# Will this change to a Trainium2 kernel pass its check?

The kernel runs 3 model parts in a row (pe, gru, lumina) on the 8 cores of one Trainium2 chip. It is written with Tile and Bass and kept as a source tree under src/, which a build step joins into one file. The check builds it, runs it in the instruction-level simulator with the race detector on, and compares the outputs with a reference. The source before the change passes.

## The change

~~~diff
--- a/src/pe/first.py
+++ b/src/pe/first.py
@@ -51,8 +51,9 @@
     def product(self, n, which, line=None):
         for part in project.product(self.k, self.p, n, which, line):
             part()
+    def turn_values(self, n, at, free):
+        project.turn_values(self.k, self.p, n, at, free)
     def values(self, n, line):
-        project.turn_values(self.k, self.p, n, (self.k.act, self.tables[2]))
         project.values(self.k, self.p, n, line)
     def spread(self, *which):
         sb, c = self.k.sb, CHUNKS[LOCAL]
@@ -87,10 +88,10 @@
         k.pool.chain(k.nc.gpsimd.memset(k.sb.pe_xo[rows, 1], 0.0))
     f.sums(0, 0, 1)
     f.root(0)
+    f.sums(1, 0)
+    f.scale(0)
     warm(k, project.BANK_SPARE, 3)
     f.early()
-    f.sums(1, 0)
-    f.scale(0)
     f.turn(0)
     f.sums(1, 1)
     f.root(1)
@@ -123,40 +124,49 @@
     f.summed(0, K, k.act)
     f.summed(0, Q, k.dve)
     f.table(1)
+    warm(k, project.BANK_SPARE, 8)
     f.ready(1)
     f.product(1, K)
     f.product(1, Q)
     f.angled(1, K)
     f.summed(1, K, k.act)
+    f.ready(2)
+    f.product(2, K)
     f.angled(1, Q)
-    f.product(1, V, k.dve)
-    f.summed(1, Q, k.dve)
+    f.summed(1, Q, k.act)
+    f.angled(2, K)
     f.blank(8, 9)
     consts.load_minus(k, loads.minus)
     vectors.load_late(k, loads.late)
-    f.ready(2)
-    f.product(2, K)
     p = f.p
+    part = project.product(k, p, 1, V, k.dve, 4)
+    part[0]()
+    part[1]()
+    f.summed(2, K, k.act)
+    s = attention.begin(k, p, f.n)
+    for i in (2, 3):
+        s.early(k, 1)
+        part[i]()
     calls = lambda which, bank, free: project.product(k, p, 2, which, None, 4, bank, free)
     part = calls(Q, project.BANKS_PRODUCT[V], lambda: p.raw[1, V])
-    s = attention.begin(k, p, f.n)
+    f.turn_values(0, 0, (k.act, f.tables[2]))
     for i in range(2):
         s.early(k, 1)
         part[i]()
-    f.angled(2, K)
-    part[2]()
-    part[3]()
-    f.summed(2, K, k.act)
-    loads.minus.done(k.pe)
-    s.early(k, 2)
+    f.turn_values(1, 256, (k.act, f.tables[2]))
     f.values(0, k.act)
     f.values(1, k.act)
-    f.angled(2, Q)
+    loads.minus.done(k.pe)
     def queries():
         k.pe.after(*p.values[2])
         f.summed(2, Q, k.act, project.BANK_SPARE)
-    p.beside = (*calls(V, project.BANK_SPARE, lambda: p.values[1]), lambda: None)
-    p.late = (lambda: f.values(2, k.act), lambda: None, queries)
+    def last_values():
+        f.angled(2, Q)
+        f.turn_values(2, 0, p.values[1])
+        f.values(2, k.act)
+    part = (*part[2:], *calls(V, project.BANK_SPARE, lambda: p.values[1]))
+    p.beside = (part[0], lambda: [part[1](), part[2]()], part[3], part[4], part[5])
+    p.late = (lambda: None, last_values, lambda: None, queries)
     p.vectors = f.vectors
     return p, s
 
--- a/src/pe/project.py
+++ b/src/pe/project.py
@@ -74,21 +74,20 @@
     outs = [(slice(64 * h, 64 * h + 64), dst[0:64, h, t0 : t0 + cols], line) for h in range(2)]
     bank = BANKS_TURN[which] if bank is None else bank
     s.turns[n, which] = rope.add(k, s.read[n, which][1], bank, cols, sb.pe_t1[:, which, 0:cols], sb.pe_t2[:, which, 0:cols], outs)
-def turn_values(k, s, n, free):
-    _, _, _, cols, _, _ = CHUNKS[ORDER[n]]
-    ps = k.sb.bank_bf(BANK_SPARE)[:, 0:cols]
+def turn_values(k, s, n, at, free):
+    cols = CHUNKS[ORDER[n]][3]
+    ps = k.sb.bank_bf(BANK_SPARE)[:, at : at + cols]
     k.pe.after(*free)
     k.pe.after(*s.raw[n, V])
-    k.pe.after(*s.values.get(n - 1, (k.act, 0)))
-    for at in range(0, cols, P):
-        inst = k.nc.tensor.transpose(ps[:, at : at + P], raw(k, n, V)[:, at : at + P], k.sb.k_ident[:, :])
-    s.turned[n] = k.pe.mark(inst)
-    s.read[n, V] = k.pe, s.turned[n]
+    for t in range(0, cols, P):
+        inst = k.nc.tensor.transpose(ps[:, t : t + P], raw(k, n, V)[:, t : t + P], k.sb.k_ident[:, :])
+    s.turned[n] = ps, k.pe.mark(inst)
+    s.read[n, V] = k.pe, k.pe.n
 def values(k, s, n, line):
     _, _, t0, cols, _, _ = CHUNKS[ORDER[n]]
-    tiles = slice(t0 // P, (t0 + cols) // P)
-    src = k.sb.bank_bf(BANK_SPARE)[:, 0:cols].rearrange("p (t h e) -> p t h e", h=2, e=64)
+    tiles, (ps, mark) = slice(t0 // P, (t0 + cols) // P), s.turned[n]
+    src = ps.rearrange("p (t h e) -> p t h e", h=2, e=64)
     dst = k.sb.pe_va[:, tiles].rearrange("p t (q e) -> p t q e", e=64)[:, :, 0:4:3]
-    line.after(k.pe, s.turned[n])
+    line.after(k.pe, mark)
     s.values[n] = line, line.mark((k.nc.scalar.copy if line is k.act else k.nc.vector.tensor_copy)(dst, src))
 
~~~

## Review

The diff moves the value turns, the sums and scale calls and the query and value products within src/pe/first.py. This look reads that file around its first hunk. Which lines hold the waits of the methods involved?

~~~text
$ cat -n src/pe/first.py | sed -n '1,80p'
1	from src.common import banks, consts, rope, tables, vectors
2	from src.common.warm import warm
3	from src.lumina import mod
4	from src.pe import attention, norm, project
5	from src.pe.config import CHUNKS, GATHERED, LOCAL, ORDER, by_block
6	from src.pe.project import K, Q, V
7	IDLE = (4, 2, 1)
8	BANKS_TILE = banks.of("tile")[:2], banks.of("tile")[2:3], banks.of("tile")[3:]
9	def blank(k, i):
10	    sb, j, h = k.sb, i // 2 % 2, i % 2
11	    cols = slice(640 * j, 640 * j + 640)
12	    part, value = ((sb.pe_qa[64:128, h, cols], 0.0), (sb.pe_ka[64:128, h, cols], 1.0), (sb.pe_va[:, 5 * h : 5 * h + 5, 64:192], 1.0))[i // 4]
13	    k.pool.after(k.pool, k.pool.n)
14	    return k.pool.chain(k.nc.gpsimd.memset(part, value))
15	def gathered(table, cols):
16	    src, out = cols.rearrange("p (t i c h) -> p i c h t", t=8, i=8, c=8), []
17	    for i in GATHERED:
18	        first, blocks, at, n, _, _ = CHUNKS[i]
19	        dst = table[:, at : at + n].rearrange("p (c i h t) -> p i c h t", c=8, i=blocks, t=8)
20	        out.append((dst, src[:, first : first + blocks]))
21	    return out
22	class First:
23	    def __init__(self, k, loads):
24	        self.k, self.loads, self.n, self.p = k, loads, norm.Norm(), project.Chunks()
25	        self.angles, self.fold, self.make, self.tables = rope.Tables(k.sb.pe_angx, project.BANK_SPARE), project.Fold(), {}, {}
26	    def sums(self, t, *halves):
27	        norm.sums(self.k, self.n, t, self.loads.x[t], halves)
28	    def root(self, t):
29	        norm.root(self.k, self.n, t)
30	    def blank(self, *parts):
31	        for i in parts:
32	            self.p.blank = blank(self.k, i)
33	    def scale(self, t):
34	        norm.scale(self.k, self.n, t)
35	    def turn(self, t):
36	        norm.turn(self.k, self.n, t, BANKS_TILE[t], project.BANK_SPARE, IDLE[t])
37	    def send(self):
38	        norm.send(self.k, self.n, BANKS_TILE[norm.OWN])
39	    def keep(self, t):
40	        norm.keep(self.k, self.n, t, BANKS_TILE[t])
41	    def early(self):
42	        self.vector = vectors.turn_early(self.k, self.loads.early, project.BANKS_PRODUCT[V])
43	    def bias(self):
44	        project.fold_bias(self.k, self.fold, self.loads.qkv, self.vector)
45	    def gain(self):
46	        project.fold_gain(self.k, self.fold, self.vector)
47	    def ready(self, n):
48	        for pair in self.fold.scaled:
49	            self.k.pe.after(*pair)
50	        norm.ready(self.k, self.n, self.k.pe, ORDER[n])
51	    def product(self, n, which, line=None):
52	        for part in project.product(self.k, self.p, n, which, line):
53	            part()
54	    def values(self, n, line):
55	        project.turn_values(self.k, self.p, n, (self.k.act, self.tables[2]))
56	        project.values(self.k, self.p, n, line)
57	    def spread(self, *which):
58	        sb, c = self.k.sb, CHUNKS[LOCAL]
59	        tables = (sb.pe_cosT, sb.pe_sinT)
60	        self.loads.angles.done(self.k.pool)
61	        if which:
62	            jobs = [(sb.pe_angn[:, a], lambda cols, a=a: gathered(tables[a], cols)) for a in which]
63	        else:
64	            jobs = [(sb.pe_angn2[:, a], lambda cols, a=a: [(by_block(tables[a], c), cols.rearrange("p (i c b) -> p i c b", c=8, b=16))]) for a in range(2)]
65	        self.make[which] = self.angles.spread(self.k, jobs)
66	    def table(self, *which):
67	        mark = self.make[which]()
68	        for n in (1, 2) if which else (0,):
69	            self.tables[n] = mark
70	    def angled(self, n, which):
71	        project.angled(self.k, self.p, n, self.tables[n], which)
72	    def summed(self, n, which, line, bank=None):
73	        project.summed(self.k, self.p, n, which, line, bank)
74	    def vectors(self):
75	        k = self.k
76	        self.p.turns[2, Q].hold(k.pe)
77	        k.cols = vectors.turn(k, self.loads.late, project.BANK_SPARE)
78	    def condition(self):
79	        k = self.k
80	        k.pe.after(k.dve, self.vector)
~~~

The old values method turns into BANK_SPARE after the mark tables[2] and then copies; rope.Tables is also given BANK_SPARE. This look follows the main routine around the diff's second and third hunks. What exactly precedes each moved call, and which readers and writers of BANK_SPARE stand around the warm call?

~~~text
$ cat -n src/pe/first.py | sed -n '80,159p'
80	        k.pe.after(k.dve, self.vector)
81	        k.silu = mod.condition(k, self.loads.cond, project.BANKS_PRODUCT[V])
82	        tables.use(k, tables.ATTENTION)
83	def run(k, loads):
84	    f = First(k, loads)
85	    loads.consts.done(k.pe)
86	    for rows in (slice(32, 64), slice(64, 128)):
87	        k.pool.chain(k.nc.gpsimd.memset(k.sb.pe_xo[rows, 1], 0.0))
88	    f.sums(0, 0, 1)
89	    f.root(0)
90	    warm(k, project.BANK_SPARE, 3)
91	    f.early()
92	    f.sums(1, 0)
93	    f.scale(0)
94	    f.turn(0)
95	    f.sums(1, 1)
96	    f.root(1)
97	    f.send()
98	    f.sums(2, 0, 1)
99	    f.root(2)
100	    f.condition()
101	    f.scale(1)
102	    f.turn(1)
103	    f.keep(1)
104	    f.scale(2)
105	    f.turn(2)
106	    f.keep(2)
107	    f.bias()
108	    f.gain()
109	    f.blank(0, 1)
110	    f.spread()
111	    warm(k, project.BANK_SPARE, 3)
112	    f.table()
113	    f.spread(0)
114	    f.ready(0)
115	    f.product(0, K)
116	    f.product(0, Q)
117	    f.angled(0, K)
118	    f.table(0)
119	    f.product(0, V, k.dve)
120	    f.angled(0, Q)
121	    f.spread(1)
122	    f.blank(2, 3, 4, 5, 6, 7)
123	    f.summed(0, K, k.act)
124	    f.summed(0, Q, k.dve)
125	    f.table(1)
126	    f.ready(1)
127	    f.product(1, K)
128	    f.product(1, Q)
129	    f.angled(1, K)
130	    f.summed(1, K, k.act)
131	    f.angled(1, Q)
132	    f.product(1, V, k.dve)
133	    f.summed(1, Q, k.dve)
134	    f.blank(8, 9)
135	    consts.load_minus(k, loads.minus)
136	    vectors.load_late(k, loads.late)
137	    f.ready(2)
138	    f.product(2, K)
139	    p = f.p
140	    calls = lambda which, bank, free: project.product(k, p, 2, which, None, 4, bank, free)
141	    part = calls(Q, project.BANKS_PRODUCT[V], lambda: p.raw[1, V])
142	    s = attention.begin(k, p, f.n)
143	    for i in range(2):
144	        s.early(k, 1)
145	        part[i]()
146	    f.angled(2, K)
147	    part[2]()
148	    part[3]()
149	    f.summed(2, K, k.act)
150	    loads.minus.done(k.pe)
151	    s.early(k, 2)
152	    f.values(0, k.act)
153	    f.values(1, k.act)
154	    f.angled(2, Q)
155	    def queries():
156	        k.pe.after(*p.values[2])
157	        f.summed(2, Q, k.act, project.BANK_SPARE)
158	    p.beside = (*calls(V, project.BANK_SPARE, lambda: p.values[1]), lambda: None)
159	    p.late = (lambda: f.values(2, k.act), lambda: None, queries)
~~~

The diff replaces turn_values and values in src/pe/project.py and uses product, raw, read, turned and values records from it. This look reads that file. Which banks do K, Q, V and BANK_SPARE name, and which waits do product, angled and summed place?

~~~text
$ cat -n src/pe/project.py | sed -n '1,80p'
1	from src.common import banks, rope
2	from src.common.names import ACT, P
3	from src.pe import norm
4	from src.pe.config import CHUNKS, KC, ORDER
5	Q, K, V = range(3)
6	BANKS_PRODUCT, BANKS_TURN, BANK_SPARE = [banks.of(n) for n in ("q", "k", "v")], banks.of("pair"), banks.of("spare")
7	BY_ACT = (0, 1)
8	class Fold:
9	    scaled, columns = (), 0
10	def fold_bias(k, f, weights, early):
11	    nc, sb = k.nc, k.sb
12	    weights.done(k.pe)
13	    k.pe.after(k.dve, early)
14	    ps = sb.bank(BANKS_PRODUCT[Q])
15	    for i in range(3):
16	        for c in range(KC):
17	            nc.tensor.matmul(ps[:, i : i + 1], lhsT=sb.w_qkv[:, i, c], rhs=sb.v_ba[:, c : c + 1], start=(c == 0), stop=False)
18	        inst = nc.tensor.matmul(ps[:, i : i + 1], lhsT=sb.v_bqkv[:, i], rhs=sb.k_ones[0:1, 0:1], start=False, stop=True)
19	    f.columns = k.pe.mark(inst)
20	def fold_gain(k, f, early):
21	    nc, sb = k.nc, k.sb
22	    for line in (k.act, k.dve):
23	        line.after(k.pe, f.columns)
24	        line.after(k.dve, early)
25	    nc.vector.tensor_copy(sb.v_cqk[:, :], sb.bank(BANKS_PRODUCT[Q])[:, 0:3])
26	    for c in range(KC):
27	        w, gain = sb.w_qkv[:, :, c], sb.v_gaf[:, c : c + 1]
28	        if c in BY_ACT:
29	            by_act = nc.scalar.activation(out=w, in_=w, func=ACT.Copy, scale=gain)
30	        else:
31	            by_dve = nc.vector.tensor_scalar_mul(w, w, gain)
32	    f.scaled = (k.act, k.act.mark(by_act)), (k.dve, k.dve.mark(by_dve))
33	class Chunks:
34	    def __init__(self):
35	        self.raw, self.read, self.turns, self.turned, self.values = {}, {}, {}, {}, {}
36	def raw(k, n, which):
37	    cols = CHUNKS[ORDER[n]][3]
38	    return (k.sb.pe_vb[:, n % 2] if which == V else k.sb.pe_qb[:, n % 2, which])[:, 0:cols]
39	def product(k, s, n, which, line=None, parts=1, bank=None, free=None):
40	    nc, sb, i, each = k.nc, k.sb, ORDER[n], KC // parts
41	    ps = sb.bank(BANKS_PRODUCT[which] if bank is None else bank)[:, 0 : CHUNKS[i][3]]
42	    def part(first):
43	        if n and not first:
44	            k.pe.after(*(free() if free else s.raw[n - 1, which]))
45	        for c in range(first, first + each):
46	            inst = nc.tensor.matmul(ps, lhsT=sb.w_qkv[:, which, c], rhs=norm.columns(k, i, c), start=(c == 0), stop=(c == KC - 1))
47	        if first + each == KC:
48	            out(inst)
49	    def out(inst):
50	        copier, dst, bias = line or k.act, raw(k, n, which), sb.v_cqk[:, which : which + 1]
51	        copier.after(k.pe, k.pe.mark(inst))
52	        copier.after(*s.read.get((n - 2, which), (k.act, 0)))
53	        if copier is k.act:
54	            inst = nc.scalar.activation(out=dst, in_=ps, func=ACT.Identity, bias=bias, scale=1.0)
55	        else:
56	            inst = nc.vector.tensor_scalar_add(dst, ps, bias)
57	        s.raw[n, which] = copier, copier.mark(inst)
58	    return [lambda at=at: part(at) for at in range(0, KC, each)]
59	def angled(k, s, n, tables, which):
60	    sb = k.sb
61	    _, _, t0, cols, _, _ = CHUNKS[ORDER[n]]
62	    before = s.turns.get((n - 1, which))
63	    k.dve.after(k.act, tables)
64	    s.read[n, which] = k.dve, rope.products(
65	        k, raw(k, n, which), s.raw[n, which], sb.pe_cosT[:, t0 : t0 + cols], sb.pe_sinT[:, t0 : t0 + cols],
66	        sb.pe_t1[:, which, 0:cols], sb.pe_t2[:, which, 0:cols], before.turned if before else None,
67	    )
68	def summed(k, s, n, which, line, bank=None):
69	    sb = k.sb
70	    _, _, t0, cols, _, _ = CHUNKS[ORDER[n]]
71	    dst, before = (sb.pe_qa, sb.pe_ka)[which], s.turns.get((n - 1, which))
72	    if before:
73	        before.hold(k.pe)
74	    outs = [(slice(64 * h, 64 * h + 64), dst[0:64, h, t0 : t0 + cols], line) for h in range(2)]
75	    bank = BANKS_TURN[which] if bank is None else bank
76	    s.turns[n, which] = rope.add(k, s.read[n, which][1], bank, cols, sb.pe_t1[:, which, 0:cols], sb.pe_t2[:, which, 0:cols], outs)
77	def turn_values(k, s, n, free):
78	    _, _, _, cols, _, _ = CHUNKS[ORDER[n]]
79	    ps = k.sb.bank_bf(BANK_SPARE)[:, 0:cols]
80	    k.pe.after(*free)
~~~

src/pe/first.py line 125 builds a table through rope.Tables, which was given BANK_SPARE, and the diff puts a warm call on BANK_SPARE right behind it; lines 39 to 57 of src/pe/project.py guard product banks by raw records. This look greps all source for warm, rope.Tables and the spare bank. Who else names the banks?

~~~text
$ grep -rnE 'def warm|warm\(|class Tables|def spread|banks\.of\(|BANK_SPARE|\.beside|\.late\b|p\.vectors|\.bank_bf\(|def hold' src
src/pe/first.py:8:BANKS_TILE = banks.of("tile")[:2], banks.of("tile")[2:3], banks.of("tile")[3:]
src/pe/first.py:25:        self.angles, self.fold, self.make, self.tables = rope.Tables(k.sb.pe_angx, project.BANK_SPARE), project.Fold(), {}, {}
src/pe/first.py:36:        norm.turn(self.k, self.n, t, BANKS_TILE[t], project.BANK_SPARE, IDLE[t])
src/pe/first.py:57:    def spread(self, *which):
src/pe/first.py:77:        k.cols = vectors.turn(k, self.loads.late, project.BANK_SPARE)
src/pe/first.py:90:    warm(k, project.BANK_SPARE, 3)
src/pe/first.py:111:    warm(k, project.BANK_SPARE, 3)
src/pe/first.py:136:    vectors.load_late(k, loads.late)
src/pe/first.py:157:        f.summed(2, Q, k.act, project.BANK_SPARE)
src/pe/first.py:158:    p.beside = (*calls(V, project.BANK_SPARE, lambda: p.values[1]), lambda: None)
src/pe/first.py:159:    p.late = (lambda: f.values(2, k.act), lambda: None, queries)
src/pe/first.py:160:    p.vectors = f.vectors
src/pe/norm.py:30:    warm(k, spare, idle)
src/pe/norm.py:39:    return [k.sb.bank_bf(bank)[:, 0 : each * P].rearrange("p (k t) -> p k t", k=each) for bank in banks]
src/pe/output.py:4:BANKS, BANK_B, BANKS_OWN, BANKS_NORM, BANKS_NORM_B = (banks.of(name) for name in ("wo", "wo_b", "own", "norm", "norm_b"))
src/pe/output.py:15:        ps = sb.bank_bf(BANKS_OWN[half])[:, 0 : 4 * OWN].rearrange("p (k t) -> p k t", k=4)
src/pe/output.py:77:    warm(3)
src/pe/output.py:79:    warm(5)
src/pe/layer.py:12:        self.early, self.late, self.consts, self.minus, self.qkv = (Batch(tc, n) for n in ("early", "late", "consts", "minus", "qkv"))
src/pe/layer.py:53:    h2 = output.run(k, own.mark, lambda count: warm(k, banks.of("warm_wo"), count))
src/pe/mlp.py:6:BANKS, BANKS_DOWN, BANK_LAST = banks.of("up"), banks.of("down"), banks.of("down_last")
src/pe/mlp.py:62:        self.a, self.b = k.sb.bank_bf(banks[0]), k.sb.bank_bf(banks[1])[0:32]
src/pe/mlp.py:77:    a, b, cols = sb.bank_bf(bank)[:, 0:P], sb.bank_bf(bank)[0:32, P : 2 * P], slice(m * P, (m + 1) * P)
src/pe/project.py:6:BANKS_PRODUCT, BANKS_TURN, BANK_SPARE = [banks.of(n) for n in ("q", "k", "v")], banks.of("pair"), banks.of("spare")
src/pe/project.py:79:    ps = k.sb.bank_bf(BANK_SPARE)[:, 0:cols]
src/pe/project.py:90:    src = k.sb.bank_bf(BANK_SPARE)[:, 0:cols].rearrange("p (t h e) -> p t h e", h=2, e=64)
src/pe/attention.py:5:BANKS_NARROW, BANKS_WIDE, BANKS_FIRST = banks.of("max")[:1], banks.of("max")[1:2], banks.of("max_first")[::2]
src/pe/attention.py:6:BANKS_SCORE, BANKS_OUT, BANKS_EARLY = banks.of("score"), banks.of("out"), banks.of("tile")[:2]
src/pe/attention.py:104:    for call in p.beside:
src/pe/attention.py:112:        if i < len(p.late):
src/pe/attention.py:113:            p.late[i]()
src/pe/attention.py:114:        if i == len(p.late):
src/pe/attention.py:115:            p.vectors()
src/gru/output.py:38:    ps = k.sb.bank_bf(bank)[0:n, 0 : KC * P]
src/gru/layer.py:24:    g, late = entry.g, output.Output(k, 2, 1, banks.of("late"))
src/gru/layer.py:27:        warm(k, banks.of("warm_gru"), 2)
src/gru/layer.py:37:        self.k, self.g, self.part = k, g, output.Output(k, 0, 2, (banks.of("early"),))
src/gru/layer.py:48:        return k.act, output.rows(k, k.sb.g_yT[:, :, :], (k.act, self.kept), banks.of("rows1_early"), k.sb.g_y1[:, 0], k.act)
src/gru/state.py:4:BANK_A, BANK_B = banks.of("state")
src/gru/steps.py:5:BANKS_RX, BANKS_Z, BANK_H = banks.of("gate_rx"), banks.of("gate_z"), banks.of("gate_h")
(65 lines in all)
~~~

The imports in lines 1 and 2 of src/pe/first.py name rope and warm from src/common, and the change passes through rope's tables, products, add and hold. This look reads src/common/rope.py. Which bytes of the given bank are written, who reads them, and when is the mark returned by table made?

~~~text
$ cat -n src/common/rope.py | sed -n '1,75p'
1	from src.common.names import P
2	class Tables:
3	    def __init__(self, wide, bank):
4	        self.wide, self.bank, self.turned, self.copied = wide, bank, 0, 0
5	    def spread(self, k, jobs):
6	        nc, at = k.nc, 0
7	        k.pool.after(k.pe, self.turned)
8	        for angles, _ in jobs:
9	            n = angles.shape[1]
10	            src = angles.unsqueeze(3).broadcast_to([P, n, 32, 2])
11	            for half in range(2):
12	                spread = k.pool.mark(nc.gpsimd.tensor_copy(self.wide[:, at : at + n, half], src))
13	            at += n
14	        return lambda: self.turn(k, jobs, spread)
15	    def turn(self, k, jobs, spread):
16	        nc, sb, at = k.nc, k.sb, 0
17	        k.pe.after(k.pool, spread)
18	        k.pe.after(k.act, self.copied)
19	        ps, todo = sb.bank_bf(self.bank), []
20	        for angles, copies in jobs:
21	            n = angles.shape[1]
22	            for t in range(at, at + n):
23	                src = self.wide[:, t].rearrange("p h i two -> p (h i two)")
24	                inst = nc.tensor.transpose(ps[:, t * P : (t + 1) * P], src, sb.k_ident[:, :])
25	            todo += copies(ps[:, at * P : (at + n) * P])
26	            at += n
27	        self.turned = k.pe.mark(inst)
28	        k.act.after(k.pe, self.turned)
29	        for dst, src in todo:
30	            self.copied = k.act.mark(nc.scalar.copy(dst, src))
31	        return self.copied
32	class Turn:
33	    def __init__(self, raw, turned, read):
34	        self.raw, self.turned, self.read = raw, turned, read
35	    def hold(self, line):
36	        for pair in self.read:
37	            line.after(*pair)
38	def products(k, raw, raw_mark, cos, sin, t1, t2, free):
39	    k.dve.after(*raw_mark)
40	    k.dve.after(k.pe, free)
41	    k.nc.vector.tensor_mul(t1, raw, cos)
42	    return k.dve.mark(k.nc.vector.tensor_mul(t2, raw, sin))
43	def add(k, mark, bank, n, t1, t2, outs):
44	    nc, sb = k.nc, k.sb
45	    ps = sb.bank(bank)[:, 0:n]
46	    k.pe.after(k.dve, mark)
47	    nc.tensor.matmul(ps, lhsT=sb.k_ident[:, :], rhs=t1, start=True, stop=False)
48	    turned = k.pe.mark(nc.tensor.matmul(ps, lhsT=sb.k_turn[:, :], rhs=t2, start=False, stop=True))
49	    read = []
50	    for rows, dst, line in outs:
51	        line.after(k.pe, turned)
52	        read.append((line, line.mark((nc.scalar.copy if line is k.act else nc.vector.tensor_copy)(dst, ps[rows]))))
53	    return Turn(mark, turned, read)
~~~

src/common/rope.py lines 24 to 31 show PE transposing the angles into the given bank and ACT copying them out, marked as copied, with PE waiting on that mark at line 18 in the next turn. Hazards: the added warm may overwrite BANK_SPARE before those copies; partial value turns share the bank; queries come later. Which instructions and waits does warm issue?

~~~text
$ cat -n src/common/warm.py | sed -n '1,20p'
1	def warm(k, bank, count):
2	    rhs = k.sb.k_mats[:, :, :].rearrange("p a b -> p (a b)")
3	    for _ in range(count):
4	        k.nc.tensor.matmul(k.sb.bank(bank), lhsT=k.sb.k_ident[:, :], rhs=rhs, start=True, stop=True)
~~~

rope.py line 31 returns the ACT mark of the last table copy, and lines 74 to 81 of src/pe/project.py make later bank users wait on marks. This look greps the bank map and the chunk shapes. How wide are the chunks?

~~~text
$ grep -rnE '"(spare|q|k|v|pair|tile|score|max|max_first|out|warm_wo)"|CHUNKS|ORDER =|LOCAL|GATHERED|def bank|psum|IDLE' src
src/pe/first.py:5:from src.pe.config import CHUNKS, GATHERED, LOCAL, ORDER, by_block
src/pe/first.py:7:IDLE = (4, 2, 1)
src/pe/first.py:8:BANKS_TILE = banks.of("tile")[:2], banks.of("tile")[2:3], banks.of("tile")[3:]
src/pe/first.py:17:    for i in GATHERED:
src/pe/first.py:18:        first, blocks, at, n, _, _ = CHUNKS[i]
src/pe/first.py:36:        norm.turn(self.k, self.n, t, BANKS_TILE[t], project.BANK_SPARE, IDLE[t])
src/pe/first.py:58:        sb, c = self.k.sb, CHUNKS[LOCAL]
src/pe/norm.py:4:from src.pe.config import CHUNKS, EPS, GATHERED, KC, LOCAL
src/pe/norm.py:49:    _, blocks, _, _, _, _ = CHUNKS[LOCAL]
src/pe/norm.py:54:    own, n = CHUNKS[i][5], CHUNKS[i][4]
src/pe/norm.py:55:    return k.sb.pe_hT[:, :, c, own : own + n] if i in GATHERED else k.sb.pe_hT2[:, c]
src/pe/norm.py:57:    if i in GATHERED:
src/pe/norm.py:59:    for t in () if i in GATHERED else LAST:
src/pe/config.py:8:CHUNKS = ((0, 4, 0, 512, 64, 0), (4, 4, 512, 512, 64, 64), (8, 2, 1024, 256, 32, 128))
src/pe/config.py:9:GATHERED, LOCAL = (0, 1), 2
src/pe/config.py:10:ORDER = (LOCAL, *GATHERED)
src/pe/layer.py:53:    h2 = output.run(k, own.mark, lambda count: warm(k, banks.of("warm_wo"), count))
src/pe/project.py:4:from src.pe.config import CHUNKS, KC, ORDER
src/pe/project.py:6:BANKS_PRODUCT, BANKS_TURN, BANK_SPARE = [banks.of(n) for n in ("q", "k", "v")], banks.of("pair"), banks.of("spare")
src/pe/project.py:37:    cols = CHUNKS[ORDER[n]][3]
src/pe/project.py:41:    ps = sb.bank(BANKS_PRODUCT[which] if bank is None else bank)[:, 0 : CHUNKS[i][3]]
src/pe/project.py:61:    _, _, t0, cols, _, _ = CHUNKS[ORDER[n]]
src/pe/project.py:70:    _, _, t0, cols, _, _ = CHUNKS[ORDER[n]]
src/pe/project.py:78:    _, _, _, cols, _, _ = CHUNKS[ORDER[n]]
src/pe/project.py:88:    _, _, t0, cols, _, _ = CHUNKS[ORDER[n]]
src/pe/attention.py:3:from src.pe.config import CHUNKS, ORDER, SCALE, TILES
src/pe/attention.py:5:BANKS_NARROW, BANKS_WIDE, BANKS_FIRST = banks.of("max")[:1], banks.of("max")[1:2], banks.of("max_first")[::2]
src/pe/attention.py:6:BANKS_SCORE, BANKS_OUT, BANKS_EARLY = banks.of("score"), banks.of("out"), banks.of("tile")[:2]
src/pe/attention.py:7:JOBS = [(j, h) for j in range(len(CHUNKS)) for h in range(2)]
src/pe/attention.py:32:    _, _, t0, n, _, _ = CHUNKS[j]
src/pe/attention.py:48:    tiles = 512 // CHUNKS[job[0]][3]
src/pe/attention.py:52:    _, _, t0, n, _, _ = CHUNKS[j]
src/pe/attention.py:61:    n = CHUNKS[j][3]
src/pe/attention.py:69:    n = CHUNKS[j][3]
src/pe/attention.py:77:    _, _, _, n, each, own = CHUNKS[j]
src/common/arena.py:27:        self._psum = nc.alloc_psum_tensor("psum_banks", [P, 8 * BANK], F32)
src/common/arena.py:30:        return [*(self._whole[n][tuple(slice(None) for _ in shapes[n])] for n in names), self._psum[:, :]]
src/common/arena.py:31:    def bank(self, first, count=1):
src/common/arena.py:32:        return self._psum[:, first * BANK : (first + count) * BANK]
src/common/arena.py:33:    def bank_bf(self, first, count=1):
(53 lines in all)
~~~

src/common/warm.py lines 3 and 4 show bare matmuls over the bank with no wait; ACT copies of table 1 (src/common/rope.py lines 28 to 30) precede the new one. The chunk widths are 256, 512, 512 in ORDER; bank numbers were not shown. This look asks how after, mark and chain make their waits.

~~~text
$ grep -rnE 'def (after|mark|chain|of|done|bank_bf)\b|class (Line|Arena|Engine|Queue)|wait_ge|then_inc|tile_critical|alloc_psum|spare|"pair"|pair=' src/common
src/common/arena.py:16:class Arena:
src/common/arena.py:27:        self._psum = nc.alloc_psum_tensor("psum_banks", [P, 8 * BANK], F32)
src/common/arena.py:33:    def bank_bf(self, first, count=1):
src/common/sections.py:9:    with k.tc.tile_critical(name=name, done=done):
src/common/sections.py:13:            line.e.nop().then_inc(fin, 1)
src/common/banks.py:6:    ("pair", (4, 5), "start", "qkv", ("tile",)),
src/common/banks.py:8:    ("spare", (7,), "start", "qkv", ()),
src/common/banks.py:65:def of(name):
src/common/lines.py:2:class Line:
src/common/lines.py:8:    def mark(self, inst):
src/common/lines.py:9:        inst.then_inc(self.sem, 1)
src/common/lines.py:12:    def chain(self, inst):
src/common/lines.py:16:    def after(self, line, value):
src/common/lines.py:18:            self.e.wait_ge(line.sem, value)
src/common/lines.py:24:        engine.dma_start(out=out, in_=in_).then_inc(self.sem, 16)
src/common/lines.py:27:    def done(self, line):
src/common/lines.py:29:            line.e.wait_ge(self.sem, self.n)
src/common/lines.py:34:            engine.dma_start(out=out, in_=by_rank[rank]).then_inc(batch.sem, 16)
src/common/stream.py:14:        self.sp.e.dma_start(out=out, in_=in_).then_inc(self.sems[lane], 16)
src/common/stream.py:33:            line.e.wait_ge(self.sems[lane], value)
src/common/results.py:20:        line.e.nop().then_inc(self.got, 1)
src/common/exchange.py:38:                    gpsimd.nop().then_inc(sem, value)
src/common/exchange.py:42:            line.e.wait_ge(sem, value)
src/common/exchange.py:49:                line.e.wait_ge(sem, count)
~~~

The earlier grep showed src/pe/attention.py lines 104 to 115 running beside, late and vectors; the diff lengthens late from three calls to four and keeps beside at five. This look opens that file, with the early method.

~~~text
$ cat -n src/pe/attention.py | sed -n '1,80p'
1	from src.common import banks, softmax
2	from src.common.names import AXIS, P
3	from src.pe.config import CHUNKS, ORDER, SCALE, TILES
4	PIECES = ((0, 512), (512, 768))
5	BANKS_NARROW, BANKS_WIDE, BANKS_FIRST = banks.of("max")[:1], banks.of("max")[1:2], banks.of("max_first")[::2]
6	BANKS_SCORE, BANKS_OUT, BANKS_EARLY = banks.of("score"), banks.of("out"), banks.of("tile")[:2]
7	JOBS = [(j, h) for j in range(len(CHUNKS)) for h in range(2)]
8	WAIT, SPARE = 0, 15
9	EARLY = 1
10	LATER = (1, 3)
11	class State:
12	    def __init__(self, k, p):
13	        self.p = p
14	        self.narrow, self.wide, self.wide_first = (softmax.Pass(slots) for slots in (BANKS_NARROW, BANKS_WIDE, BANKS_FIRST))
15	        self.score_ring, self.early_ring = softmax.Pass(BANKS_SCORE), softmax.Pass(BANKS_EARLY)
16	        self.rows, self.scored, self.weighed, self.inverse, self.divided = {}, {}, {}, {}, {}
17	        self.first, self.maxes, row = [], [], None
18	        for i, job in enumerate(JOBS):
19	            first, second, finish = max_units(k, self, job, i < EARLY)
20	            self.first += first if i < EARLY else []
21	            units = second if i < EARLY else [unit for pair in zip(first, second) for unit in pair]
22	            at = 0 if i == 1 else 2
23	            self.maxes += [*units[:at], *([row] if row else []), *units[at:]]
24	            row = finish
25	        self.maxes += [lambda: None, row]
26	    def early(self, k, count):
27	        for _ in range(count):
28	            self.first.pop(0)()
29	def max_units(k, s, job, early):
30	    sb, nc = k.sb, k.nc
31	    j, h = job
32	    _, _, t0, n, _, _ = CHUNKS[j]
33	    tiles = n // P
34	    m, marks = sb.pe_m1[:, h, 0:tiles], []
35	    def unit(t, i):
36	        k0, width = PIECES[i]
37	        if (t, i) == (0, 0):
38	            s.p.turns[ORDER.index(j), 0].hold(k.pe)
39	        ring = ((s.early_ring if early else s.narrow), (s.wide if s.score_ring.count else s.wide_first))[i]
40	        softmax.max_unit(k, ring, sb.pe_qa[:, h, t0 + t * P : t0 + (t + 1) * P], sb.pe_ka[:, h], k0, width, sb.pe_m2[:, h, t, i : i + 1])
41	        if (t, i) == (tiles - 1, 1):
42	            k.dve.after(*ring.read[ring.count - 1])
43	            marks.append(k.dve.mark(nc.vector.reduce_max(out=m, in_=sb.pe_m2[:, h, 0:tiles], axis=AXIS.X)))
44	    def finish():
45	        s.rows[job] = k.act, softmax.max_rows(k, m, marks[0], tiles, s.narrow, sb.pe_qa[64:65, h, t0 : t0 + n], k.act)
46	    return [lambda t=t: unit(t, 0) for t in range(tiles)], [lambda t=t: unit(t, 1) for t in range(tiles)], finish
47	def units_of(job):
48	    tiles = 512 // CHUNKS[job[0]][3]
49	    return [(job, t, tiles) for t in range(0, TILES, tiles)]
50	def score(k, s, job, t, tiles):
51	    sb, (j, h) = k.sb, job
52	    _, _, t0, n, _, _ = CHUNKS[j]
53	    probs = (sb.pe_PT0, sb.pe_PT1)[h]
54	    if t == 0:
55	        k.pe.after(*s.rows[job])
56	    free = (k.pe, s.weighed.get((j - 1, h, t + tiles - 1)))
57	    keys = [sb.pe_ka[:, h, u * P : (u + 1) * P] for u in range(t, t + tiles)]
58	    s.scored[job, t] = softmax.score_unit(k, s.score_ring, sb.pe_qa[:, h, t0 : t0 + n], keys, n, SCALE, probs[:, t : t + tiles, 0:n], free)
59	def value(k, s, job, t, tiles):
60	    sb, (j, h) = k.sb, job
61	    n = CHUNKS[j][3]
62	    probs = (sb.pe_PT0, sb.pe_PT1)[h]
63	    if t == 0:
64	        k.pe.after(k.dve, s.divided.get((j - 1, h)))
65	    for u in range(t, t + tiles):
66	        s.weighed[j, h, u] = softmax.value_unit(k, sb.bank(BANKS_OUT[h])[:, 0:n], sb.pe_va[:, u, h * P : h * P + P], probs[:, u, 0:n], s.scored[job, t], u == 0, u == TILES - 1)
67	def invert(k, s, job):
68	    sb, (j, h) = k.sb, job
69	    n = CHUNKS[j][3]
70	    mine, sums = softmax.halves(h == 1)
71	    k.act.after(k.pe, s.weighed[j, h, TILES - 1])
72	    k.act.after(k.dve, s.divided.get((j - 1, h)))
73	    k.act.chain(softmax.log(k, sb.pe_ln[mine, 0:n], sb.bank(BANKS_OUT[h])[sums, 0:n]))
74	    s.inverse[job] = k.act.mark(softmax.inverse(k, sb.pe_rl[mine, 0:n], sb.pe_ln[mine, 0:n]))
75	def divide(k, s, job):
76	    sb, (j, h) = k.sb, job
77	    _, _, _, n, each, own = CHUNKS[j]
78	    mine = softmax.halves(h == 1)[0]
79	    src = sb.bank(BANKS_OUT[h])[mine, 0:n].rearrange("p (c w) -> p c w", w=each)
80	    rec = sb.pe_rl[mine, 0:n].rearrange("p (c w) -> p c w", w=each)
~~~

The late closures were not placed by those lines, which stop at 80; early pops four units in both versions. src/common/lines.py carries mark and after, and arena line 27 allocates PSUM raw. This look reads lines.py. Does mark or after add any wait by itself on a line that only issues matmuls, as warm does?

~~~text
$ cat -n src/common/lines.py | sed -n '1,35p'
1	from src.common.cores import arms
2	class Line:
3	    def __init__(self, tc, engine, name):
4	        self.e, self.name = engine, name
5	        self.sem = tc.alloc_semaphore(f"line_{name}")
6	        self.n = 0
7	        self.seen = {}
8	    def mark(self, inst):
9	        inst.then_inc(self.sem, 1)
10	        self.n += 1
11	        return self.n
12	    def chain(self, inst):
13	        value = self.mark(inst)
14	        self.after(self, value)
15	        return value
16	    def after(self, line, value):
17	        if value and self.seen.get(line.name, 0) < value:
18	            self.e.wait_ge(line.sem, value)
19	            self.seen[line.name] = value
20	class Batch:
21	    def __init__(self, tc, name):
22	        self.name, self.sem, self.n = name, tc.alloc_semaphore(f"batch_{name}"), 0
23	    def load(self, engine, out, in_):
24	        engine.dma_start(out=out, in_=in_).then_inc(self.sem, 16)
25	        self.n += 16
26	        return self
27	    def done(self, line):
28	        if line.seen.get(self.name, 0) < self.n:
29	            line.e.wait_ge(self.sem, self.n)
30	            line.seen[self.name] = self.n
31	def load_own(engine, loads):
32	    for _, rank in arms(engine):
33	        for batch, out, by_rank in loads:
34	            engine.dma_start(out=out, in_=by_rank[rank]).then_inc(batch.sem, 16)
35	    for batch, _, _ in loads:
~~~

Lines 80 onward of src/pe/attention.py decide where beside, late and vectors run. This look opens them. At which job and unit are last_values and queries emitted in the new lists?

~~~text
$ cat -n src/pe/attention.py | sed -n '80,150p'
80	    rec = sb.pe_rl[mine, 0:n].rearrange("p (c w) -> p c w", w=each)
81	    k.dve.after(k.act, s.inverse[job])
82	    s.divided[job] = k.dve.mark(k.nc.vector.tensor_mul(sb.pe_mix[mine, :, own : own + each], src, rec))
83	    if h == 1:
84	        k.pool.after(k.dve, s.divided[job])
85	        k.x.scatter(f"mix{j}", sb.pe_mixall[:, :, own : own + each], sb.pe_mix[:, :, own : own + each])
86	        if j < 2:
87	            k.x.arrived(k.pool, f"mix{j}")
88	def begin(k, p, n):
89	    for which in range(2):
90	        p.turns[1, which].hold(k.pe)
91	    k.pe.after(k.pool, p.blank)
92	    for pair in n.copied.values():
93	        k.pe.after(*pair)
94	    return State(k, p)
95	def run(k, p, s, behind_projections, after_maxes):
96	    for n in (0, 2):
97	        p.turns[n, 1].hold(k.pe)
98	    for n, which in ((1, 0), (2, 1)):
99	        k.pe.after(*p.raw[n, which])
100	    k.pe.after(*s.early_ring.read[s.early_ring.count - 1])
101	    maxes = s.maxes
102	    units = [unit for job in JOBS for unit in units_of(job)]
103	    later, last = {}, []
104	    for call in p.beside:
105	        maxes.pop(0)()
106	        call()
107	    k.pe.after(*s.wide_first.read[s.wide_first.count - 1])
108	    beside = len(maxes)
109	    for i in range(len(units) + 2 + LATER[-1]):
110	        if i < len(units):
111	            score(k, s, *units[i])
112	        if i < len(p.late):
113	            p.late[i]()
114	        if i == len(p.late):
115	            p.vectors()
116	            behind_projections()
117	        while maxes and len(maxes) > beside - (i + 1 - WAIT) * beside / (len(units) - SPARE - WAIT):
118	            maxes.pop(0)()
119	            if not maxes:
120	                last = after_maxes()
121	        if last:
122	            last.pop(0)()
123	        if 2 <= i < len(units) + 2:
124	            job, t, tiles = units[i - 2]
125	            k.pe.after(*p.values[(1, 1, 1, 1, 2, 2, 2, 2, 0, 0)[t]])
126	            value(k, s, job, t, tiles)
127	            if t + tiles == TILES:
128	                later[i + LATER[0]] = lambda job=job: invert(k, s, job)
129	                later[i + LATER[1]] = lambda job=job: divide(k, s, job)
130	        if i in later:
131	            later[i]()
132	    return s
~~~

src/common/banks.py lines 6 and 8 gave pair banks 4 and 5 and spare bank 7. This look reads the rest of that map. Which banks do q, k, v, tile, score, max and out have?

~~~text
$ cat -n src/common/banks.py | sed -n '1,75p'
1	from src.common.stages import STAGES
2	ROWS = (
3	    ("tile", (0, 1, 4, 5), "start", "qkv", ()),
4	    ("q", (2,), "start", "qkv", ()),
5	    ("k", (3,), "start", "qkv", ()),
6	    ("pair", (4, 5), "start", "qkv", ("tile",)),
7	    ("v", (6,), "start", "qkv", ()),
8	    ("spare", (7,), "start", "qkv", ()),
9	    ("max", (0, 1, 2), "att", "att", ()),
10	    ("max_first", (1, 2, 3, 4), "att", "att", ("max",)),
11	    ("score", (3, 4, 5), "att", "att", ("max_first",)),
12	    ("out", (6, 7), "att", "att", ()),
13	    ("own", (1, 2), "att", "att", ("max", "max_first")),
14	    ("mod", (0,), "att", "att", ("max",)),
15	    ("wo", (0, 1, 2, 3), "wo", "wo", ()),
16	    ("norm_b", (0, 1), "wo", "wo", ("wo",)),
17	    ("wo_b", (6,), "wo", "wo", ()),
18	    ("norm", (4, 5), "wo", "wo", ()),
19	    ("warm_wo", (3,), "wo", "wo", ("wo",)),
20	    ("up", (0, 1, 2, 3, 6, 7, 4, 5), "up", "up", ()),
21	    ("down", (0, 1, 2, 3), "down", "down", ()),
22	    ("rows0", (4, 7), "gru_out", "gru_out", ()),
23	    ("gate_rx", (0, 1), "gru", "gru", ()),
24	    ("gate_z", (2, 3), "gru", "gru", ()),
25	    ("gate_h", (4,), "gru", "gru", ()),
26	    ("state", (5, 6), "down", "gru", ()),
27	    ("warm_gru", (7,), "gru", "gru", ()),
28	    ("shift", (7, 3), "gru", "gru", ("gate_z", "warm_gru")),
29	    ("angles", (1,), "gru", "gru", ("gate_rx",)),
30	    ("late", (1, 3), "gru", "gru_out", ("gate_rx", "gate_z", "shift", "angles")),
31	    ("norm_x", (0, 2), "gru_out", "l_in", ()),
32	    ("rows1_late", (5,), "gru_out", "l_in", ()),
33	    ("down_last", (5,), "l_in", "l_in", ("rows1_late",)),
34	    ("warm_in", (3,), "l_in", "l_in", ()),
35	    ("pack", (0, 1, 2), "l_qkv", "l_qkv", ()),
36	    ("mean", (3, 4), "l_qkv", "l_qkv", ()),
37	    ("rows0_last", (5,), "l_qkv", "l_qkv", ()),
38	    ("l_v", (6, 7), "l_qkv", "l_qkv", ()),
39	    ("l_score", (0, 1, 2), "l_att", "l_att", ()),
40	    ("l_max", (3, 4, 5), "l_att", "l_att", ()),
41	    ("l_out", (3, 4, 5), "l_att", "l_att", ("l_max",)),
42	    ("l_row", (6, 7), "l_att", "l_att", ()),
43	    ("warm_att", (7,), "l_att", "l_att", ("l_row",)),
44	    ("early", (7,), "l_att", "l_att", ("l_row", "warm_att")),
45	    ("part", (0, 1, 2, 6), "l_wo", "l_wo", ()),
46	    ("sum", (7, 0), "l_wo", "l_wo", ("part",)),
47	    ("rows1_early", (2,), "l_wo", "l_wo", ("part",)),
48	    ("l_norm", (3, 4), "l_wo", "l_wo", ()),
49	    ("warm_wo2", (5,), "l_wo", "l_wo", ()),
50	    ("gate", (0, 2), "l_ff", "l_ff", ()),
51	    ("gated", (1, 6), "l_ff", "l_ff", ()),
52	    ("part2", (3, 4, 5, 7), "l_down", "l_down", ()),
53	    ("sum2", (0, 6), "l_down", "l_down", ()),
54	    ("rows2", (1, 2), "l_down", "l_down", ()),
55	)
56	def checked(rows):
57	    stage, table = STAGES.index, {}
58	    for i, (name, banks, first, last, _) in enumerate(rows):
59	        for other, others, a, b, _ in rows[:i]:
60	            meet = stage(first) <= stage(b) and stage(a) <= stage(last) and set(banks) & set(others)
61	            assert not meet or other in rows[i][4], (other, name)
62	        table[name] = banks
63	    return table
64	TABLE = checked(ROWS)
65	def of(name):
66	    banks = TABLE[name]
67	    return banks[0] if len(banks) == 1 else banks
~~~

src/common/lines.py lines 8 to 19 show that mark only increments and that waits come from after, so warm.py lines 3 and 4 add none. src/pe/attention.py places last_values at i = 1 and queries at i = 3; banks.py gives v bank 6, spare 7, out 6 and 7. Does the check on the changed kernel report the warm-up overwrite of the sine tables in bank 7?

## Verdict

1. The change adds warm(k, BANK_SPARE, 8) directly after f.table(1), regroups the products and value turns, and delays the last queries.
2. Table 1: rope.py lines 20 to 30 have PE transpose angles into bank 7 from column 0; ACT waits for PE, then copies them to pe_sinT. PE's wait on copied (line 18) precedes these transposes and covers the previous table.
3. Before the change, PE went on to products in banks 2, 3 and 6; the next bank 7 writer, turn_values, waited on tables[2], the mark of those copies.
4. Now warm.py lines 3 and 4 issue eight matmuls over bank 7 without a wait. Lines.py lines 8 to 19 add none, and f.ready(1) comes after them. ACT may still be reading the bank while PE overwrites it. This hazard likely fires.
5. Bank 7 afterwards: the first two turns occupy bf16 columns 0 to 255 and 256 to 767; the V product waits on values[1], the last turn waits on raw[2, V], and queries wait on values[2]. ACT's copy of values 0 waits for its own turn alone, and turn 1 no longer waits for that copy; their columns differ, and this stays open.
6. Bank 6: the Q product waits on raw[1, V]. Attention first writes it at i = 2; turn_values at i = 1 waits on ACT's later raw[2, V], covering raw[2, Q]. Bank 6 is closed.
7. vectors runs at i = 4, after queries at i = 3. That order is closed. The moved sums and scale at the start were not opened in norm.py and stay open, but weigh less than step 4.

Forecast: data race.

## The check

~~~text
tile_stack_pe_gru_lumina.py: 48 modules, 2316 lines
E   concourse.bass_interp.WorkerRaceCondition: Worker process crashed during simulation: 1 (exit code 1), 2 (exit code 1), 3 (exit code 1), 4 (exit code 1), 5 (exit code 1), 6 (exit code 1), 7 (exit code 1), 8 (exit code 1)
E   Worker 1 raised bass_rust.PsumBankConflict: PSUM bank conflict (core 0): Activation READ(psum_banks) and the earlier PE WRITE(psum_banks) both use PSUM bank 7, partitions 0-31, and nothing orders them: the earlier instruction is PE instruction #131 and engine Activation is only synchronized with PE instructions through #129. Two engines may not access one 2048-byte PSUM bank within the same 32-partition quadrant at the same time, reads included and whether or not their bytes overlap (here partitions 0-127 on PE and 0-127 on Activation): the bank is one single-ported RAM per partition and the hardware does not arbitrate. On trn2 the NEFF runs to completion and NRT reports TRAINIUM_NC_ERROR_TYPE_PSUM_COLLISION (NRT_EXEC_COMPLETED_WITH_ERR, code 1004), a colliding read can return corrupted data and a colliding Activation or DVE write is mostly dropped; measured for every pairing of a PE write, an Activation read or write and a DVE read or write in one block, clean across quadrants and across banks. Order the two with a semaphore wait, or put them on different banks. (neuron-cc's sch
E   Prior Instruction I-934 :  PE Matmult out=[dt.float32@psum_banks_set+3584:[[4096, 128], [1, 512]]] in=[dt.bfloat16@timed_kernel/k_mats_94_set:[[512, 128], [1, 512]], dt.bfloat16@timed_kernel/k_mats_94_set:[[512, 128], [1, 128]]] start_tensor_calc=True stop_tensor_calc=True tile_size=(128, 128) tile_position=(0, 0)  layer=timed_kernel
E   Current Instruction I-931 : ACT TensorCopy wait:S[line_pe]>=15 out=[dt.bfloat16@timed_kernel/pe_sinT_133_set:[[1280, 128], [16, 4], [64, 8], [1, 16]]] in=[dt.bfloat16@psum_banks_set+7168:[[8192, 128], [1, 64], [128, 8]]]  update:S[line_act]++1 layer=timed_kernel
E   Prior WRITE AP: PhysicalAccessPattern(ap=[[4096, 128], [1, 512]], offset=3584, dtype=dt.float32, dynamic_ap_info=None, memref='psum_banks', memsetref='psum_banks_set', shape_register=None, bass_ap=None)
E   Current READ AP: PhysicalAccessPattern(ap=[[8192, 128], [1, 64], [128, 8]], offset=7168, dtype=dt.bfloat16, dynamic_ap_info=None, memref='psum_banks', memsetref='psum_banks_set', shape_register=None, bass_ap=None)
E   Prior Instruction Traceback:
E     File "test_sim_stack_pe_gru_lumina.py", line 1161, in test_tile_stack_pe_gru_lumina
E       _rtest()
E     File "test_sim_stack_pe_gru_lumina.py", line 867, in test_tile_stack_pe_gru_lumina
E       _ret = tile_stack_pe_gru_lumina_kernel(tc, ins, outs)
E     File "src/main.py:35, in tile_stack_pe_gru_lumina_kernel
E       schedule__run(k)
E     File "src/schedule.py:15, in schedule__run
E       schedule__stages(k)
E     File "src/schedule.py:21, in schedule__stages
E       y, last_product, entry, angles = pe_layer__run(k)
E     File "src/pe/layer.py:27, in pe_layer__run
E       projected, s = pe_first__run(k, loads)
E     File "src/pe/first.py:127, in pe_first__run
E       common_warm__warm(k, pe_project__BANK_SPARE, 8)
E     File "src/common/warm.py:4, in common_warm__warm
E       k.nc.tensor.matmul(k.sb.bank(bank), lhsT=k.sb.k_ident[:, :], rhs=rhs, start=True, stop=True)
E   Current Instruction Traceback:
E     File "test_sim_stack_pe_gru_lumina.py", line 1161, in test_tile_stack_pe_gru_lumina
E       _rtest()
E     File "test_sim_stack_pe_gru_lumina.py", line 867, in test_tile_stack_pe_gru_lumina
E       _ret = tile_stack_pe_gru_lumina_kernel(tc, ins, outs)
E     File "src/main.py:35, in tile_stack_pe_gru_lumina_kernel
E       schedule__run(k)
E     File "src/schedule.py:15, in schedule__run
E       schedule__stages(k)
E     File "src/schedule.py:21, in schedule__stages
E       y, last_product, entry, angles = pe_layer__run(k)
E     File "src/pe/layer.py:27, in pe_layer__run
E       projected, s = pe_first__run(k, loads)
E     File "src/pe/first.py:126, in pe_first__run
E       f.table(1)
E     File "src/pe/first.py:68, in table
E       mark = self.make[which]()
...
E       return lambda: self.turn(k, jobs, spread)
E     File "src/common/rope.py:30, in turn
E       self.copied = k.act.mark(nc.scalar.copy(dst, src))
E   (The other workers' errors are in this exception's `raised`, and on stderr.)
1 failed
~~~

## Finding the cause

The check reports what was forecast: PE matmul I-934 from the new warm writes bank 7 while ACT copy I-931 of table 1 reads it. The start's sums and scale order stayed open, as did what follows warm. This look reads src/pe/norm.py. What does ready wait for?

~~~text
$ cat -n src/pe/norm.py | sed -n '1,75p'
1	from src.common import consts
2	from src.common.names import ALU, CORES, P
3	from src.common.warm import warm
4	from src.pe.config import CHUNKS, EPS, GATHERED, KC, LOCAL
5	OWN, LAST = 0, (1, 2)
6	class Norm:
7	    def __init__(self):
8	        self.sums, self.stats, self.roots, self.rows, self.turned, self.copied = {}, {}, {}, {}, {}, {}
9	def rows_of(k, t):
10	    return k.sb.pe_x[:, t - 1] if t else k.sb.pe_xo[:, 0]
11	def sums(k, s, t, x_batch, halves):
12	    x_batch.done(k.dve)
13	    for half in halves:
14	        s.sums[t] = k.dve.mark(k.nc.vector.bn_stats(k.sb.v_st[:, t, half], rows_of(k, t)[:, 512 * half : 512 * half + 512]))
15	def root(k, s, t):
16	    nc, sb, rs = k.nc, k.sb, k.sb.v_rs[:, t : t + 1]
17	    k.dve.after(k.dve, s.sums[t])
18	    s.stats[t] = k.dve.mark(nc.vector.bn_aggr(sb.v_mv[:, t], sb.v_st[:, t].rearrange("p a b -> p (a b)")))
19	    k.pool.after(k.dve, s.stats[t])
20	    k.pool.chain(nc.gpsimd.tensor_scalar_add(rs, sb.v_mv[:, t, 1:2], EPS))
21	    s.roots[t] = k.pool.mark(consts.inverse_root(k, rs, 1))
22	def scale(k, s, t):
23	    nc, sb = k.nc, k.sb
24	    k.dve.after(k.pool, s.roots[t])
25	    k.dve.after(k.dve, s.stats[t])
26	    s.rows[t] = k.dve.mark(
27	        nc.vector.tensor_scalar(out=sb.pe_hn[:, t], in0=rows_of(k, t), scalar1=sb.v_mv[:, t, 0:1], scalar2=sb.v_rs[:, t : t + 1], op0=ALU.subtract, op1=ALU.mult)
28	    )
29	def turn(k, s, t, banks, spare, idle):
30	    warm(k, spare, idle)
31	    k.pe.after(k.dve, s.rows[t])
32	    for i, ps in enumerate(turned(k, banks)):
33	        for c in range(ps.shape[1]):
34	            chunk = i * ps.shape[1] + c
35	            inst = k.nc.tensor.transpose(ps[:, c], k.sb.pe_hn[:, t, chunk:1024:KC], k.sb.k_ident[:, :])
36	        s.turned[t, i] = k.pe.mark(inst)
37	def turned(k, banks):
38	    each = KC // len(banks)
39	    return [k.sb.bank_bf(bank)[:, 0 : each * P].rearrange("p (k t) -> p k t", k=each) for bank in banks]
40	def send(k, s, banks):
41	    nc, hs, half = k.nc, k.sb.pe_hs, KC // 2
42	    for i, (line, copy, ps) in enumerate(zip((k.act, k.dve), (nc.scalar.copy, nc.vector.tensor_copy), turned(k, banks))):
43	        line.after(k.pe, s.turned[OWN, i])
44	        dst = hs[:, half * i : half * i + half].rearrange("p k (i b) -> p k i b", b=16)
45	        s.copied[OWN, i] = line, line.mark(copy(dst, ps.rearrange("p k (b i) -> p k i b", i=8)))
46	        k.pool.after(*s.copied[OWN, i])
47	    k.x.gather("h", k.sb.pe_hT[:, :, :, :].rearrange("p r k t -> p r (k t)"), hs[:, :, :].rearrange("p k t -> p (k t)"))
48	def keep(k, s, t, banks):
49	    _, blocks, _, _, _, _ = CHUNKS[LOCAL]
50	    dst = k.sb.pe_hT2[:, :, :].rearrange("p k (c i b) -> p k i c b", c=CORES, i=blocks)[:, :, t - LAST[0]]
51	    k.act.after(k.pe, s.turned[t, 0])
52	    s.copied[t] = k.act, k.act.mark(k.nc.scalar.copy(dst, turned(k, banks)[0].rearrange("p k (c b) -> p k c b", b=16)))
53	def columns(k, i, c):
54	    own, n = CHUNKS[i][5], CHUNKS[i][4]
55	    return k.sb.pe_hT[:, :, c, own : own + n] if i in GATHERED else k.sb.pe_hT2[:, c]
56	def ready(k, s, line, i):
57	    if i in GATHERED:
58	        k.x.arrived(line, "h")
59	    for t in () if i in GATHERED else LAST:
60	        line.after(*s.copied[t])
~~~

src/pe/norm.py lines 56 to 58 show that ready(1), behind the warm call, waits for the gathered rows. The message counts bank sharing without common bytes, so the two value turns in bank 7 need a second look. Which pages state when the bank conflict check fires?

~~~text
$ grep -rnE 'PsumBankConflict|PSUM bank conflict|bank conflict|PSUM_COLLISION|single-ported' docs
(library or docs, not printed)
~~~

The pages' rule decides whether unordered accesses to bank 7 at distinct bytes count. This look greps the libraries for the same check.

~~~text
$ grep -rnE 'PsumBankConflict|psum_bank_conflict|PSUM bank conflict|PSUM_COLLISION' lib/concourse
(library or docs, not printed)
~~~

The bank rule decides how the value copies must wait. This look reads the changed part of src/pe/first.py, whose new lines are now in src. Does ACT meet, between the turn of values 0 and its copy, any wait on a PE mark at or after the turn of values 1?

~~~text
$ cat -n src/pe/first.py | sed -n '120,173p'
120	    f.product(0, V, k.dve)
121	    f.angled(0, Q)
122	    f.spread(1)
123	    f.blank(2, 3, 4, 5, 6, 7)
124	    f.summed(0, K, k.act)
125	    f.summed(0, Q, k.dve)
126	    f.table(1)
127	    warm(k, project.BANK_SPARE, 8)
128	    f.ready(1)
129	    f.product(1, K)
130	    f.product(1, Q)
131	    f.angled(1, K)
132	    f.summed(1, K, k.act)
133	    f.ready(2)
134	    f.product(2, K)
135	    f.angled(1, Q)
136	    f.summed(1, Q, k.act)
137	    f.angled(2, K)
138	    f.blank(8, 9)
139	    consts.load_minus(k, loads.minus)
140	    vectors.load_late(k, loads.late)
141	    p = f.p
142	    part = project.product(k, p, 1, V, k.dve, 4)
143	    part[0]()
144	    part[1]()
145	    f.summed(2, K, k.act)
146	    s = attention.begin(k, p, f.n)
147	    for i in (2, 3):
148	        s.early(k, 1)
149	        part[i]()
150	    calls = lambda which, bank, free: project.product(k, p, 2, which, None, 4, bank, free)
151	    part = calls(Q, project.BANKS_PRODUCT[V], lambda: p.raw[1, V])
152	    f.turn_values(0, 0, (k.act, f.tables[2]))
153	    for i in range(2):
154	        s.early(k, 1)
155	        part[i]()
156	    f.turn_values(1, 256, (k.act, f.tables[2]))
157	    f.values(0, k.act)
158	    f.values(1, k.act)
159	    loads.minus.done(k.pe)
160	    def queries():
161	        k.pe.after(*p.values[2])
162	        f.summed(2, Q, k.act, project.BANK_SPARE)
163	    def last_values():
164	        f.angled(2, Q)
165	        f.turn_values(2, 0, p.values[1])
166	        f.values(2, k.act)
167	    part = (*part[2:], *calls(V, project.BANK_SPARE, lambda: p.values[1]))
168	    p.beside = (part[0], lambda: [part[1](), part[2]()], part[3], part[4], part[5])
169	    p.late = (lambda: None, last_values, lambda: None, queries)
170	    p.vectors = f.vectors
171	    return p, s
~~~

ACT meets no such wait: first.py lines 152 to 158 let it copy values 0 after the first mark alone, while line 156 writes bank 7. The PSUM page (docs/trainium-docs/memories/02-psum.md) says the detector reports accesses of two engines to the same bank and quadrant when nothing orders them, also at different bytes, so the gap that step 5 of the trace left open counts. Do two added waits let the kernel pass?

The message names PE matmul I-934, from src/pe/first.py line 127, and ACT copy I-931, from src/common/rope.py line 30 under line 126: both use bank 7. ACT waits for the transposes (PE mark 15), but the added warm(k, BANK_SPARE, 8) follows them on PE without waiting for the copies. A PE wait on tables[1] before warm orders them; ready(1) would wait there next for the gathered rows. The same missing order also lies at lines 152 to 157: the change lets turn_values(1, 256) write bank 7 while ACT may copy values 0, since values waits on turned[0] alone and turn_values lost its wait on the previous values. Distinct bytes do not excuse that; a wait of ACT for turned[1] before the copies gives an order.

~~~diff
--- a/src/pe/first.py
+++ b/src/pe/first.py
@@ -124,6 +124,7 @@
     f.summed(0, K, k.act)
     f.summed(0, Q, k.dve)
     f.table(1)
+    k.pe.after(k.act, f.tables[1])
     warm(k, project.BANK_SPARE, 8)
     f.ready(1)
     f.product(1, K)
@@ -154,6 +155,7 @@
         s.early(k, 1)
         part[i]()
     f.turn_values(1, 256, (k.act, f.tables[2]))
+    k.act.after(k.pe, p.turned[1][1])
     f.values(0, k.act)
     f.values(1, k.act)
     loads.minus.done(k.pe)
~~~

The conflict on bank 7 between warm and the table copies should be gone, and the value copies should no longer meet the second turn. Both added waits name marks whose instructions are issued earlier and depend on nothing behind them, so no deadlock should arise. The kernel likely passes with outputs that match the reference.

~~~text
tile_stack_pe_gru_lumina.py: 48 modules, 2318 lines
Relative error of output 0 in the simulator: 2.944e-03
Relative error of output 1 in the simulator: 4.073e-03
Relative error of output 2 in the simulator: 4.555e-03
1 passed
~~~

The fix was run again with one part left out at a time (lines of the changed kernel):
- src/pe/first.py:127: needed; without it: E   concourse.bass_interp.WorkerRaceCondition: Worker process crashed during simulation: 1 (exit code 1), 2 (exit code 1), 3 (exit code 1), 4 (exit code 1), 5 (exit code 1), 6 (exit code 1), 7 (exit c
- src/pe/first.py:157: needed; without it: E   concourse.bass_interp.WorkerRaceCondition: Worker process crashed during simulation: 1 (exit code 1), 2 (exit code 1), 3 (exit code 1), 4 (exit code 1), 6 (exit code 1), 7 (exit code 1), 8 (exit c

## Why

In src/pe/first.py the added warm(k, BANK_SPARE, 8) makes PE write PSUM bank 7 right after f.table(1), with nothing ordering it behind the ACT copies of src/common/rope.py line 30 from that bank into pe_sinT; the check raised PsumBankConflict between these two. The change opened a second gap: turn_values(1, 256) could write bank 7 while ACT copied values 0, which waited for the first turn alone. With PE waiting for tables[1] before warm, and ACT for turned[1] before the value copies, the kernel passed. Leaving out either wait gave WorkerRaceCondition; those cut-off lines name no bank, so they do not isolate the second conflict. In these runs bank 7 failed where a PE write and ACT's copies lacked an order, and held where waits ordered them.

Read before the verdict: src/pe/first.py:1-80, src/pe/first.py:80-159, src/pe/project.py:1-80, src/common/rope.py:1-75, src/common/warm.py:1-20, src/pe/attention.py:1-80, src/common/lines.py:1-35, src/pe/attention.py:80-150, src/common/banks.py:1-75.
